# Will this change to a Trainium2 kernel pass its check?

The kernel runs 4 model parts in a row (moonenc, mixerb, ret350, qwenmoe) on the 8 cores of one Trainium2 chip. It is written with Tile and Bass and kept as a source tree under src/, which a build step joins into one file. The check builds it, runs it in the instruction-level simulator with the race detector on, and compares the outputs with a reference. The source before the change passes.

## The change

~~~diff
--- a/src/common/stream.py
+++ b/src/common/stream.py
@@ -7,7 +7,7 @@
     return [(whole, whole[:, w * i : w * i + w], src[:, w * i : w * i + w]) for i in range(n)]
 def columns(whole, src, width):
     return [(whole, whole[:, :, at : at + width], src[:, :, at : at + width]) for at in range(0, whole.shape[2], width)]
-def issue(k, engine, loads, after=None):
+def issue(k, engine, loads, after=None, landed=None):
     at, first = 0, k.streamed
     if after is not None:
         early.take(k, writes=[x for i, (x, _, _) in enumerate(loads) if all(x is not y for y, _, _ in loads[:i])], engine=engine)
@@ -18,7 +18,7 @@
             n += 1
         done = {(k.ring[(first + i) % RING], 16): [loads[at][0]] for i in range(at, n)}
         if after is not None and at == 0:
-            early.take(k, writes=[k.sent[after]], engine=engine)
+            early.take(k, [landed] if landed is not None else (), [k.sent[after]], engine=engine)
         with k.tc.tile_critical(name=f"load{first + at}", done=done):
             for i in range(at, n):
                 engine.dma_start(out=loads[i][1], in_=loads[i][2]).then_inc(k.ring[(first + i) % RING], 16)
--- a/src/mixerb/channels.py
+++ b/src/mixerb/channels.py
@@ -14,7 +14,7 @@
     start(k, t)
     for b in range(NB):
         nc.tensor.matmul(halves(a)[b // 3][:, b % 3], z[:, b * 128 : b * 128 + 128], eye, start=False, stop=False, skip_group_check=True)
-    for n, wait in ((2, (s.dve, 1)), (1, (s.dve, 2)), (1, (s.dve, 3)), (1, (s.dve, 5)), (1, (s.pool, 1))):
+    for n, wait in ((3, (s.dve, 1)), (2, (s.dve, 2)), (2, (s.dve, 3)), (2, (s.dve, 5)), (1, (s.pool, 1))):
         nc.tensor.wait_ge(*wait)
         warm.fill(k, n, 0)
     nc.tensor.wait_ge(s.dve, 6)
@@ -78,20 +78,16 @@
                 lhs, rhs = t["w_c0down"][:, m, b * 128 : b * 128 + 128], t["mhid"][:, m // 6, m % 6]
                 mm = nc.tensor.matmul(outs[j][:, b % 3], lhs, rhs, start=False, stop=m == FB - 1, skip_group_check=True)
         mm.then_inc(s.pe, 1)
-    nc.vector.wait_ge(s.pe, 1)
-    nc.vector.tensor_copy(t["y1T0"], outs[0][:, :, main]).then_inc(s.dve, 1)
-    nc.vector.tensor_copy(t["y1U0"], outs[0][:, :, rest]).then_inc(s.dve, 1)
-    nc.scalar.wait_ge(s.pe, 2)
-    nc.scalar.copy(t["y1T1"], outs[1][:, :, main]).then_inc(s.act, 1)
-    nc.scalar.copy(t["y1U1"], outs[1][:, :, rest]).then_inc(s.act, 1)
     done[s.pe, 2] = [t["mhid"], t["w_c0down"], a.pairs[3][:]]
-    done[s.dve, 1], done[s.dve, 2] = [t["y1T0"]], [t["y1U0"], a.pairs[3][:]]
-    done[s.act, 1], done[s.act, 2] = [t["y1T1"]], [t["y1U1"], a.pairs[3][:]]
+    for j in range(2):
+        nc.scalar.wait_ge(s.pe, j + 1)
+        for i, (n, at) in enumerate((("y1T", main), ("y1U", rest))):
+            nc.scalar.copy(t[f"{n}{j}"], outs[j][:, :, at]).then_inc(s.act, 1)
+            done[s.act, 2 * j + i + 1] = [t[f"{n}{j}"]] + [a.pairs[3][:]] * (i == j == 1)
 def rows(k, s, y, t, done, first):
     nc, a, (pe, act) = k.nc, k.arena, first
     ps = a.bank16(1, 0)[0:OWN, 0 : NB * 128]
-    nc.tensor.wait_ge(y.dve, 2)
-    nc.tensor.wait_ge(y.act, 2)
+    nc.tensor.wait_ge(y.act, 4)
     for n, at in (("y1T", slice(0, MAIN)), ("y1U", slice(MAIN, OWN))):
         for b in range(NB):
             mm = nc.tensor.transpose(ps[at, b * 128 : b * 128 + 128], t[f"{n}{b // 3}"][:, b % 3, :], k.c["ident"])
--- a/src/mixerb/tokens.py
+++ b/src/mixerb/tokens.py
@@ -1,4 +1,4 @@
-from src.common import early
+from src.common import early, warm
 from src.common.types import ACT
 from src.mixerb.config import CH, OWN, TB
 def run(k, s, t):
@@ -16,6 +16,7 @@
             mm.then_inc(s.pe, 1)
             nc.scalar.wait_ge(s.pe, m + 1)
             nc.scalar.activation(t["u"][:, m, :], out, ACT.Gelu_apprx_tanh).then_inc(s.act, 1)
+        warm.fill(k, 2, 3)
         for half in range(2):
             for r in range(4 * half, 4 * half + 4):
                 out = zps[half][:, (r % 4) * CH : (r % 4) * CH + CH]
@@ -24,6 +25,7 @@
                         nc.tensor.wait_ge(s.act, m + 1)
                     mm = nc.tensor.matmul(out, t["w_td0"][:, m, r, :], t["u"][:, m, :], start=r % 4 == 0 and m == 0, stop=m == TB - 1, skip_group_check=True)
             mm.then_inc(s.pe, 1)
+        warm.fill(k, 2, 3).then_inc(s.pe, 1)
         nc.vector.wait_ge(s.pe, 4)
         nc.vector.tensor_copy(t["z"][:, 0 : 4 * CH], zps[0]).then_inc(s.dve, 1)
         nc.scalar.wait_ge(s.pe, 5)
@@ -31,6 +33,7 @@
         done[s.pe, 3] = [t["b_tu0"], t["w_tu0"], t["h_all"], k.c["ident"]]
         done[s.act, 3] = [t["u"], a.pairs[0][:], a.pairs[2][:]]
         done[s.pe, 5] = [t["u"], t["w_td0"], *(p[:] for p in a.pairs[0:3])]
+        done[s.pe, 6] = [k.c["zeros"], a.pairs[3][:]]
         done[s.dve, 1] = [t["z"], a.pairs[1][:]]
         done[s.act, 4] = [t["z"], a.pairs[1][:]]
 
--- a/src/moonenc/run.py
+++ b/src/moonenc/run.py
@@ -25,7 +25,7 @@
 def rest(k, t, w, i, done, fillers):
     early.take(k, [k.c["minus_half"]], [k.c["mv"]])
     out = output.emit(k, k.ticks[0], t, w, done, fillers)
-    ready = normed.emit(k, k.ticks[1], t, out, t["gain"][:, 1, i, :], done, (k.ticks[0].pe, 2), (3, 0, 2, 1), beside=lambda: ffn.start(k, t, i))
+    ready = normed.emit(k, k.ticks[1], t, out, t["gain"][:, 1, i, :], done, (k.ticks[0].pe, 2), (4, 0, 3, 2), beside=lambda: ffn.start(k, t, i))
     return ffn.emit(k, k.ticks[2], t, w, i, done, ready), (k.ticks[2].pe, 4)
 def layer_to_layer(k, t, w, w_next, fillers):
     with ticks.section(k, "encoder") as done:
--- a/src/qwenmoe/attention.py
+++ b/src/qwenmoe/attention.py
@@ -10,6 +10,8 @@
     nc, a = k.nc, k.arena
     ps = [a.bank(i // 2, i % 2)[:, 0 : 128 * (u + 1)] for i, (_, u) in enumerate(UNITS)]
     flips = [a.bank16(*at)[:, 0 : 128 * (u + 1)].rearrange("p (c q) -> p c q", q=128) for at, (_, u) in zip(((2, 0), (2, 1), (0, 0), (0, 1)), UNITS)]
+    project.values(k, j, t, 0)
+    project.keep(k, j, t, 0)
     nc.tensor.wait_ge(j.dve, 25)
     for i, (h, u) in enumerate(UNITS):
         scores(nc, k, t, ps[i], h, u).then_inc(s.pe, 1)
@@ -18,13 +20,11 @@
         total, rstd, bias = t["qsum"][:, i : i + 1], t["qrs"][:, u : u + 1], t["nm"][:, 4 + i : 5 + i]
         nc.gpsimd.wait_ge(s.dve, i + 1)
         nc.gpsimd.tensor_tensor(bias, t["nm"][:, i : i + 1], rstd, op=ALU.mult).then_inc(s.pool, 1)
-        if i == 3:
-            project.keep(k, j, t, 0)
         nc.scalar.wait_ge(s.pool, i + 1)
         nc.scalar.activation(p(t, i), ps[i], ACT.Exp, bias=bias, scale=rstd, accum_out=total).then_inc(s.act, 1)
+    project.values(k, j, t, 1)
     project.keep(k, j, t, 1)
     for u in range(2):
-        project.values(k, j, t, u)
         for i in (2 * u, 2 * u + 1):
             norm(nc, s, t, i)
             flip(nc, k, s, t, flips, i)
--- a/src/ret350/rows.py
+++ b/src/ret350/rows.py
@@ -4,8 +4,8 @@
 def emit(k, s, y, t, y1T, done):
     nc, a = k.nc, k.arena
     sq, ps, each = t["sq"], a.bank(0, 0)[0:1, 0:OWN], NB // 2
-    for j, ready in enumerate((y.dve, y.act)):
-        nc.vector.wait_ge(ready, 1)
+    for j in range(2):
+        nc.vector.wait_ge(y.act, 2 * j + 1)
         nc.vector.tensor_tensor(sq[:, each * j : each * j + each], y1T[j], y1T[j], op=ALU.mult).then_inc(s.dve, 1)
     nc.tensor.wait_ge(s.dve, 2)
     for b in range(RB):
--- a/src/schedule.py
+++ b/src/schedule.py
@@ -58,7 +58,7 @@
         moonenc_load.tables(k, me)
         ret350_load.gaps(k, rt)
         warm.run(k, 11, 3)
-        stream.issue(k, nc.sync, l0[6:], after="qkv0")
+        stream.issue(k, nc.sync, l0[6:], after="qkv0", landed=layers[0]["qkv_all"])
         moonenc_load.biases(k, me)
         columns.load(k, nc.sync, k.rows_of_columns)
         columns.load_own(k, nc.sync, k.rows_of_columns[columns.ROWS - 1 : columns.ROWS], k.ins["mixerb_b_td0"], own)
~~~

## Review

The diff moves project.values(0) and project.keep(0) to the front of the attention code in src/qwenmoe/attention.py, and values(1) to just before keep(1), behind the loop of scores, so PE and copy order around the scores may change. Where are values and keep defined, and which waits name counts in src/qwenmoe?

~~~text
$ grep -rnE 'def (values|keep|emit|run|scores|norm|flip)|project\.|wait_ge\(' src/qwenmoe
src/qwenmoe/output.py:9:def run(k, s, t):
src/qwenmoe/output.py:21:            nc.vector.wait_ge(s.pe, 1 + u)
src/qwenmoe/project.py:5:def emit(k, s, t, done):
src/qwenmoe/project.py:27:        nc.tensor.wait_ge(*ready[b])
src/qwenmoe/project.py:41:    nc.vector.wait_ge(s.pe, 1)
src/qwenmoe/project.py:52:def values(k, s, t, u):
src/qwenmoe/project.py:58:def keep(k, s, t, u):
src/qwenmoe/project.py:59:    k.nc.scalar.wait_ge(s.pe, 4 + u)
src/qwenmoe/project.py:63:    nc.vector.wait_ge(s.pe, pe)
src/qwenmoe/project.py:65:        nc.vector.wait_ge(s.dve, dve + 3 * half)
src/qwenmoe/project.py:68:        nc.vector.wait_ge(s.dve, dve + 3 * half + 2)
src/qwenmoe/rows.py:4:def emit(k, s, t, x, done):
src/qwenmoe/rows.py:8:    nc.tensor.wait_ge(s.dve, 1)
src/qwenmoe/rows.py:13:    nc.vector.wait_ge(s.pe, 1)
src/qwenmoe/rows.py:15:    nc.gpsimd.wait_ge(s.dve, 2)
src/qwenmoe/rows.py:17:    nc.vector.wait_ge(s.pool, 1)
src/qwenmoe/rows.py:18:    nc.vector.wait_ge(s.dve, 2)
src/qwenmoe/rows.py:20:    nc.tensor.wait_ge(s.dve, 3)
src/qwenmoe/rows.py:25:    nc.vector.wait_ge(s.pe, 2)
src/qwenmoe/rows.py:27:    nc.vector.wait_ge(s.dve, 4)
src/qwenmoe/run.py:14:        project.emit(k, k.ticks[2], t, done)
src/qwenmoe/attention.py:9:def emit(k, s, j, t, done):
src/qwenmoe/attention.py:13:    nc.tensor.wait_ge(j.dve, 25)
src/qwenmoe/attention.py:16:        nc.vector.wait_ge(s.pe, i + 1)
src/qwenmoe/attention.py:19:        nc.gpsimd.wait_ge(s.dve, i + 1)
src/qwenmoe/attention.py:22:            project.keep(k, j, t, 0)
src/qwenmoe/attention.py:23:        nc.scalar.wait_ge(s.pool, i + 1)
src/qwenmoe/attention.py:25:    project.keep(k, j, t, 1)
src/qwenmoe/attention.py:27:        project.values(k, j, t, u)
src/qwenmoe/attention.py:33:        nc.tensor.wait_ge(j.act, 7 + u)
src/qwenmoe/attention.py:35:        nc.scalar.wait_ge(s.pe, MIXED[u][1])
src/qwenmoe/attention.py:44:def scores(nc, k, t, ps, h, u):
src/qwenmoe/attention.py:50:def norm(nc, s, t, i):
src/qwenmoe/attention.py:52:    nc.vector.wait_ge(s.act, i + 1)
src/qwenmoe/attention.py:54:    nc.vector.wait_ge(s.dve, P_READY[i] - 1)
src/qwenmoe/attention.py:56:def flip(nc, k, s, t, flips, i):
src/qwenmoe/attention.py:57:    nc.tensor.wait_ge(s.dve, P_READY[i])
src/qwenmoe/attention.py:61:    nc.vector.wait_ge(s.pe, FLIPPED[i])
src/qwenmoe/attention.py:66:    nc.tensor.wait_ge(s.dve, MIXED[u][0])
~~~

The grep answered: values stands at src/qwenmoe/project.py:52 and keep at line 58, keep waits at line 59 for count 4+u, and attention.py:33 waits for j.act 7+u. Following those calls of the diff: which counts, banks and waits does the whole of project.py set, and what guards values once it runs ahead of the wait for j.dve 25?

~~~text
$ cat -n src/qwenmoe/project.py | sed -n '1,75p'
1	from src.common import columns, split
2	from src.common.types import ACT, ALU
3	from src.qwenmoe.config import COLS, NB, OWN, TOKENS
4	ON_ACT = (2, 5, 8, 11, 13, 15)
5	def emit(k, s, t, done):
6	    nc, a, gain = k.nc, k.arena, columns.of(k, "q_a")
7	    src = t["n_all"].rearrange("p r (b t) -> p b r t", b=NB)
8	    rstd, inverse, rest = (t["qrow_all"][:, w].rearrange("p r f -> p (r f)") for w in range(3))
9	    spread, by_token = a.bank(0, 0)[:, 0:TOKENS], a.bank(0, 1)[:, 0:2]
10	    ready, counts = [], [0, 0]
11	    for b in range(2 * NB):
12	        act = b in ON_ACT
13	        dst, x, g = t["hv"][:, b].rearrange("p (r t) -> p r t", t=OWN), src[:, b % NB], gain[:, b : b + 1]
14	        if act:
15	            nc.scalar.activation(dst, x, ACT.Copy, scale=g).then_inc(s.act, 1)
16	        else:
17	            nc.vector.tensor_scalar(dst, x, g, None, op0=ALU.mult).then_inc(s.dve, 1)
18	        counts[act] += 1
19	        ready.append((s.act if act else s.dve, counts[act]))
20	    for b in range(2 * NB):
21	        if b == NB:
22	            split.spread(k, spread, rstd, rest)
23	            for u in range(2):
24	                at = slice(128 * u, 128 * u + 128)
25	                mm = split.column(k, by_token[:, u : u + 1], rstd[:, at], rest[:, at], u == 0)
26	            mm.then_inc(s.pe, 1)
27	        nc.tensor.wait_ge(*ready[b])
28	        for half in range(2):
29	            lhs = t["wq"][:, b, 128 * half : 128 * half + 128]
30	            nc.tensor.matmul(a.bank(2, half)[:, 0:TOKENS], lhs, t["hv"][:, b, :], start=b == 0, stop=False)
31	    for half in range(2):
32	        mm = nc.tensor.matmul(a.bank(2, half)[:, 0:TOKENS], t["b_qk"][:, 0, half, :], inverse, start=False, stop=True)
33	    mm.then_inc(s.pe, 1)
34	    for half in range(2):
35	        out = a.bank(1, half)[:, 0:TOKENS]
36	        for b in range(NB):
37	            lhs = t["wf_k"][:, b, 128 * half : 128 * half + 128]
38	            nc.tensor.matmul(out.rearrange("p (r t) -> p r t", t=OWN), lhs, src[:, b], start=b == 0, stop=False)
39	        mm = nc.tensor.matmul(out, t["b_qk"][:, 1, half, :], inverse, start=False, stop=True)
40	    mm.then_inc(s.pe, 1)
41	    nc.vector.wait_ge(s.pe, 1)
42	    for n in ("qcos", "qsin"):
43	        nc.vector.tensor_tensor(t[n + "_k"], t[n], spread, op=ALU.mult).then_inc(s.dve, 1)
44	    nc.vector.tensor_copy(t["qrs"], by_token).then_inc(s.dve, 1)
45	    turn(nc, s, t, a.bank(2), t["qq"], (t["qcos_s"], t["qsin_s"]), 2, 13)
46	    turn(nc, s, t, a.bank(1), t["qk2"], (t["qcos_k"], t["qsin_k"]), 3, 19)
47	    done[s.pe, 3] = [t["wf_k"], t["wq"], t["b_qk"]]
48	    done[s.pe, 5] = [*(t[n] for n in ("n_all", "raw_v", "hv", "b_v", "qrow_all")), k.c["ones"], *(p[:] for p in a.pairs)]
49	    done[s.act, 8] = [t["n_all"], t["hv"], k.c["cols"], t["qv"], t["qrs"], a.pairs[3][:]]
50	    names = ("n_all", "qk2", "qq", "qcos", "qsin", "qcos_s", "qsin_s", "qcos_k", "qsin_k", "qrs", "qta", "qtb", "hv")
51	    done[s.dve, 25] = [*(t[n] for n in names), k.c["cols"], *(a.pairs[i][:] for i in (0, 1, 2))]
52	def values(k, s, t, u):
53	    ps, at = k.arena.bank(3, u)[:, 0:COLS], slice(u * 128, u * 128 + 128)
54	    k.nc.tensor.matmul(ps, t["qrow_all"][:, 1].rearrange("p r f -> p (r f)")[:, at], t["b_v"], start=True, stop=False)
55	    for b in range(2 * NB):
56	        mm = k.nc.tensor.matmul(ps, t["hv"][:, b, at], t["raw_v"][:, b, :], start=False, stop=b == 2 * NB - 1)
57	    mm.then_inc(s.pe, 1)
58	def keep(k, s, t, u):
59	    k.nc.scalar.wait_ge(s.pe, 4 + u)
60	    k.nc.scalar.activation(t["qv"][:, u, :], k.arena.bank(3, u)[:, 0:COLS], ACT.Copy, scale=t["qrs"][:, u : u + 1]).then_inc(s.act, 1)
61	def turn(nc, s, t, ps, out, tables, pe, dve):
62	    c, sn = tables
63	    nc.vector.wait_ge(s.pe, pe)
64	    for half, last in ((0, ALU.subtract), (1, ALU.add)):
65	        nc.vector.wait_ge(s.dve, dve + 3 * half)
66	        nc.vector.tensor_tensor(t["qta"], ps[:, half, 0:TOKENS], c, op=ALU.mult).then_inc(s.dve, 1)
67	        nc.vector.tensor_tensor(t["qtb"], ps[:, 1 - half, 0:TOKENS], sn, op=ALU.mult).then_inc(s.dve, 1)
68	        nc.vector.wait_ge(s.dve, dve + 3 * half + 2)
69	        nc.vector.tensor_tensor(out[:, half, :], t["qta"], t["qtb"], op=last).then_inc(s.dve, 1)
~~~

project.py showed that values waits for nothing itself, keep waits for s.pe 4+u alone, and keep's scale reads qrs, which DVE writes at line 44 after ten scaled blocks and two table products, thirteenth on s.dve. Hazard: keep(0) may read qrs unordered. From the diff's hunk: what in attention.py orders keep's read of qrs and the bank of pair 3?

~~~text
$ cat -n src/qwenmoe/attention.py | sed -n '1,80p'
1	from src.common import transposes
2	from src.common.types import ACT, ALU, AX
3	from src.qwenmoe import project
4	from src.qwenmoe.config import HEADS
5	UNITS = [(h, u) for u in range(2) for h in range(HEADS)]
6	P_READY = (6, 8, 12, 14)
7	FLIPPED = (5, 6, 8, 9)
8	MIXED = ((10, 7), (18, 10))
9	def emit(k, s, j, t, done):
10	    nc, a = k.nc, k.arena
11	    ps = [a.bank(i // 2, i % 2)[:, 0 : 128 * (u + 1)] for i, (_, u) in enumerate(UNITS)]
12	    flips = [a.bank16(*at)[:, 0 : 128 * (u + 1)].rearrange("p (c q) -> p c q", q=128) for at, (_, u) in zip(((2, 0), (2, 1), (0, 0), (0, 1)), UNITS)]
13	    nc.tensor.wait_ge(j.dve, 25)
14	    for i, (h, u) in enumerate(UNITS):
15	        scores(nc, k, t, ps[i], h, u).then_inc(s.pe, 1)
16	        nc.vector.wait_ge(s.pe, i + 1)
17	        nc.vector.tensor_reduce(t["nm"][:, i : i + 1], ps[i], axis=AX.X, op=ALU.max, negate=True).then_inc(s.dve, 1)
18	        total, rstd, bias = t["qsum"][:, i : i + 1], t["qrs"][:, u : u + 1], t["nm"][:, 4 + i : 5 + i]
19	        nc.gpsimd.wait_ge(s.dve, i + 1)
20	        nc.gpsimd.tensor_tensor(bias, t["nm"][:, i : i + 1], rstd, op=ALU.mult).then_inc(s.pool, 1)
21	        if i == 3:
22	            project.keep(k, j, t, 0)
23	        nc.scalar.wait_ge(s.pool, i + 1)
24	        nc.scalar.activation(p(t, i), ps[i], ACT.Exp, bias=bias, scale=rstd, accum_out=total).then_inc(s.act, 1)
25	    project.keep(k, j, t, 1)
26	    for u in range(2):
27	        project.values(k, j, t, u)
28	        for i in (2 * u, 2 * u + 1):
29	            norm(nc, s, t, i)
30	            flip(nc, k, s, t, flips, i)
31	        for i in (2 * u, 2 * u + 1):
32	            copy(nc, s, t, flips, i)
33	        nc.tensor.wait_ge(j.act, 7 + u)
34	        mix(nc, a, s, t, u)
35	        nc.scalar.wait_ge(s.pe, MIXED[u][1])
36	        nc.scalar.copy(t[f"mix{u}"], a.bank(3, u)[:, 0 : HEADS * 128]).then_inc(s.act, 1)
37	    done[s.act, 5] = [t["mix0"]]
38	    done[s.pool, 4] = [t["nm"], t["qrs"]]
39	    done[s.act, 6] = [t["nm"], t["qrs"], t["p"], t["qsum"], t["mix1"], *(x[:] for x in a.pairs)]
40	    done[s.pe, 10] = [*(t[n] for n in ("qq", "qk2", "mask", "p", "p0", "p1", "qv")), k.c["ident"], *(x[:] for x in a.pairs)]
41	    done[s.dve, 18] = [*(t[n] for n in ("nm", "qsum", "p", "p0", "p1")), *(x[:] for x in a.pairs)]
42	def p(t, i):
43	    return t["p"][:, i, 0 : 128 * (i // 2 + 1)]
44	def scores(nc, k, t, ps, h, u):
45	    rows, n = slice(64 * h, 64 * h + 64), 128 * (u + 1)
46	    for half in range(2):
47	        q, key = t["qq"][rows, half, u * 128 : u * 128 + 128], t["qk2"][rows, half, 0:n]
48	        nc.tensor.matmul(ps, q, key, start=half == 0, stop=False, skip_group_check=True)
49	    return nc.tensor.matmul(ps[:, n - 128 : n], k.c["ident"], t["mask"], start=False, stop=True, skip_group_check=True)
50	def norm(nc, s, t, i):
51	    total = t["qsum"][:, i : i + 1]
52	    nc.vector.wait_ge(s.act, i + 1)
53	    nc.vector.reciprocal(total, total).then_inc(s.dve, 1)
54	    nc.vector.wait_ge(s.dve, P_READY[i] - 1)
55	    nc.vector.tensor_scalar(p(t, i), p(t, i), total, None, op0=ALU.mult).then_inc(s.dve, 1)
56	def flip(nc, k, s, t, flips, i):
57	    nc.tensor.wait_ge(s.dve, P_READY[i])
58	    transposes.blocks(nc, flips[i], p(t, i), k.c["ident"], 128).then_inc(s.pe, 1)
59	def copy(nc, s, t, flips, i):
60	    h, u = UNITS[i]
61	    nc.vector.wait_ge(s.pe, FLIPPED[i])
62	    nc.vector.tensor_copy(t["p0"][:, h, u * 128 : u * 128 + 128], flips[i][:, 0, :]).then_inc(s.dve, 1)
63	    if u == 1:
64	        nc.vector.tensor_copy(t["p1"][:, h, :], flips[i][:, 1, :]).then_inc(s.dve, 1)
65	def mix(nc, a, s, t, u):
66	    nc.tensor.wait_ge(s.dve, MIXED[u][0])
67	    for h in range(HEADS):
68	        out, cols = a.bank(3, u)[:, 128 * h : 128 * h + 128], slice(128 * h, 128 * h + 128)
69	        parts = [(t["qv"][:, 0, cols], t["p0"][:, h, u * 128 : u * 128 + 128])] + [(t["qv"][:, 1, cols], t["p1"][:, h, :])] * u
70	        for i, (v, pT) in enumerate(parts):
71	            mm = nc.tensor.matmul(out, v, pT, start=h == 0 and i == 0, stop=i == u, skip_group_check=True)
72	    mm.then_inc(s.pe, 1)
~~~

The first grep placed project.emit at src/qwenmoe/run.py:14. Does run.py put both emits in one critical section, with no fence between them that would order DVE's write of qrs ahead of the Scalar read in keep(0)?

~~~text
$ cat -n src/qwenmoe/run.py | sed -n '1,50p'
1	from src.common import early, exchange, ticks
2	from src.qwenmoe import attention, output, project, rows
3	def rows_out(k, t, x, done):
4	    rows.emit(k, k.ticks[1], t, x, done)
5	def send_rows(k, t, x):
6	    exchange.gather(k, "n", t["n_all"], x.rearrange("p b t -> p (b t)"), "R p f -> S p R f")
7	def send_norms(k, t):
8	    exchange.gather(k, "nr", t["qrow_all"], t["qrow"].rearrange("p w f -> p (w f)"), "R p (w f) -> S p w R f", sizes={"w": 3})
9	def residual_out(k, t, y2):
10	    exchange.gather(k, "res", k.res, y2[32:64, :], "R p f -> S R p f")
11	    output.residual(k, t)
12	def attend(k, t):
13	    with ticks.section(k, "qwen_heads") as done:
14	        project.emit(k, k.ticks[2], t, done)
15	        attention.emit(k, k.ticks[4], k.ticks[2], t, done)
16	    for h in range(2):
17	        exchange.gather(k, f"mix{h}", t[f"mix{h}_all"], t[f"mix{h}"], "R p f -> S p R f")
18	def finish(k, t):
19	    output.run(k, k.ticks[2], t)
20	    sends = []
21	    for u in range(2):
22	        dst, land = k.outs[3][u * 128 : u * 128 + 128, :].rearrange("p (r n) -> p r n", r=8), t[f"y3_{u}_all"]
23	        slot = lambda r, land=land: land if r is None else land[:, r, :]
24	        sends.append((f"y3_{u}", slot, t[f"y3_{u}"], [(dst, land)]))
25	    exchange.to_rank0(k, sends)
26	    pairs = [x[:] for x in k.arena.pairs]
27	    early.take(k, [t[n] for n in ("raw_v", "raw_q", "raw", "qw_o", "wf_k", "wq")], [*pairs, k.c["mv"], t["p"]], engine=k.nc.sync)
28	    exchange.store(k, sends)
~~~

In attention.py line 13 was PE's wait for j.dve 25 ahead of values, line 23's pool wait stood before keep(0), and run.py lines 13 to 15 hold both emits in one section with no fence between. Hazard two is the diff's warm.fill and landed use. How do warm.fill and early.take order accesses in src/common?

~~~text
$ grep -rnE 'def (fill|run|take|section|spread|column|issue)|wait_ge|zeros|tile_critical|return |yield' src/common
src/common/norm.py:10:    nc.vector.wait_ge(s.dve, dve)
src/common/norm.py:12:    nc.vector.wait_ge(s.dve, dve + 1)
src/common/norm.py:14:    nc.gpsimd.wait_ge(s.dve, dve + 2)
src/common/norm.py:18:    k.nc.vector.wait_ge(s.pool, pool)
src/common/norm.py:24:    return slice(x.start_partition(), x.start_partition() + x.shape[0])
src/common/norm.py:25:def columns(k, s, ps, squares, col, scale, eps, pe, dve, pool, spare):
src/common/norm.py:31:    nc.vector.wait_ge(s.pe, pe + 1)
src/common/norm.py:33:    nc.gpsimd.wait_ge(s.dve, dve + 1)
src/common/norm.py:35:    nc.vector.wait_ge(s.pool, pool + 1)
src/common/norm.py:38:    nc.tensor.wait_ge(s.dve, dve + 2)
src/common/warm.py:1:def run(k, count, pair, half=1):
src/common/warm.py:2:    with k.tc.tile_critical(name="warm", done={(k.warm, 1): [k.c["zeros"], k.arena.pairs[pair][:]]}):
src/common/warm.py:4:def fill(k, count, pair, half=1):
src/common/warm.py:5:    moving = k.c["zeros"].unsqueeze(1).to_broadcast([128, 4, 128])
src/common/warm.py:8:        mm = k.nc.tensor.matmul(out, k.c["zeros"], moving, start=True, stop=True)
src/common/warm.py:9:    return mm
src/common/arena.py:28:        return flat[:] if len(shape) == 2 else split(flat[:], shape[1:])
src/common/arena.py:35:        return out
src/common/arena.py:38:        return split(t[:], [2, 512]) if half is None else t[:, half * 512 : half * 512 + 512]
src/common/arena.py:40:        return self.bank(pair, half).bitcast(BF16)
src/common/arena.py:44:    return ap.rearrange(f"p ({' '.join(names)}) -> p {' '.join(names)}", **sizes)
src/common/split.py:5:    nc.vector.wait_ge(s.dve, dve + 1)
src/common/split.py:7:def column(k, out, hi, lo, start):
src/common/split.py:10:    return k.nc.tensor.matmul(out, lo, one, start=False, stop=True, skip_group_check=True)
src/common/split.py:11:def spread(k, out, hi, lo):
src/common/split.py:14:    return k.nc.tensor.matmul(out, ones, lo, start=False, stop=True)
src/common/stream.py:4:    return [tc.alloc_semaphore(f"ring{i}") for i in range(RING)]
src/common/stream.py:7:    return [(whole, whole[:, w * i : w * i + w], src[:, w * i : w * i + w]) for i in range(n)]
src/common/stream.py:8:def columns(whole, src, width):
src/common/stream.py:9:    return [(whole, whole[:, :, at : at + width], src[:, :, at : at + width]) for at in range(0, whole.shape[2], width)]
src/common/stream.py:10:def issue(k, engine, loads, after=None):
src/common/stream.py:22:        with k.tc.tile_critical(name=f"load{first + at}", done=done):
src/common/early.py:1:def take(k, reads=(), writes=(), engine=None):
src/common/early.py:15:            last = k.nc.scalar.copy(x[first], k.c["zeros"][row, 0:1] if len(x.shape) == 2 else k.c["zeros"][row, 0:1].unsqueeze(2))
src/common/early.py:18:    return last
src/common/consts.py:4:    return [
src/common/consts.py:7:        ("zeros", [128, 128], BF16),
src/common/consts.py:18:    nc.gpsimd.memset(c["zeros"], 0.0)
src/common/consts.py:28:    return c["ident"][0:rows, lo:hi].unsqueeze(2).to_broadcast([rows, hi - lo, width])
src/common/transposes.py:7:    return last
(54 lines in all)
~~~

Hazard one depends on how the simulator judges accesses that no semaphore orders, and those lines of src/qwenmoe did not show it. Following the qrs write at project.py line 44 and the read at line 60: where do the docs state what the race detector treats as ordered?

~~~text
$ grep -rnE '[Rr]ace.?detect|happens.before|vector clock|race condition|data race' docs
(library or docs, not printed)
~~~

docs/trainium-docs/memories/02-psum.md line 206 speaks of two engines' unordered accesses to one PSUM bank and quadrant, which the detector reports as PsumBankConflict; it did not show an activation's scale operand. In lib, which file holds the race detector? The landed question stays open, since the src/common grep gave single matching lines and not the body of early.take.

~~~text
$ grep -rnE 'class \w*(Race|PsumBank)\w*|def \w*(race|happens|ordered)\w*|happens.before' lib/concourse
(library or docs, not printed)
~~~

The src/common grep showed warm.fill at src/common/warm.py:4 with no wait inside, and early.take at src/common/early.py:1, but not which tile early.take waits on. From the schedule hunk: which lines of src/ write or name qkv_all, k.sent and after, so that landed can be placed against its producer?

~~~text
$ grep -rnE 'qkv_all|k\.sent|y\.dve|y\.act|qkv0|stream\.issue|def gather' src
src/mixerb/channels.py:93:    nc.tensor.wait_ge(y.dve, 2)
src/mixerb/channels.py:94:    nc.tensor.wait_ge(y.act, 2)
src/schedule.py:36:    landing = [w[n] for w in layers for n in ("qkv_all", "mix_all")] + [mx["h_all"], mx["z_all"], rt["hr0_all"], rt["hr1_all"], rt["po0_all"], rt["po1_all"], rt["ms_all"]]
src/schedule.py:49:        stream.issue(k, nc.sync, l0[0:6])
src/schedule.py:61:        stream.issue(k, nc.sync, l0[6:], after="qkv0")
src/schedule.py:71:        stream.issue(k, nc.sync, l1, after="heads0")
src/schedule.py:79:        stream.issue(k, nc.sync, lm[0:7], after="qkv1")
src/schedule.py:83:        stream.issue(k, nc.sync, lm[7:12], after="heads1")
src/schedule.py:92:        stream.issue(k, nc.sync, lm[12:13], after="rows")
src/schedule.py:97:        stream.issue(k, nc.sync, lm[13:] + lr["w_k"] + lr["w_q"] + lr["w_v"] + lr["w_g"] + lr["w_o"], after="chans")
src/schedule.py:113:        stream.issue(k, nc.sync, lr["w_up"] + raw_k + lr["w_down0"], after="ms")
src/schedule.py:116:        stream.issue(k, nc.sync, lr["w_down1"] + raw_q, after="po1")
src/schedule.py:130:        stream.issue(k, nc.sync, raw_v + qwenmoe_load.weight(k, qw, "w_o", "qw_o"), after="n")
src/ret350/rows.py:7:    for j, ready in enumerate((y.dve, y.act)):
src/common/stream.py:21:            early.take(k, writes=[k.sent[after]], engine=engine)
src/common/exchange.py:4:LANES = ["qkv0", "heads0", "qkv1", "heads1", "rows", "chans", "hr0", "hr1", "ms", "po0", "po1", "n", "nr", "mix0", "mix1", "y0", "y1", "y2", "res", "y3_0", "y3_1"]
src/common/exchange.py:9:def gather(k, lane, out, src, pattern, sizes=None):
src/common/exchange.py:12:    k.sent[lane] = src
src/common/exchange.py:17:    k.sent[lane] = src
src/moonenc/turn.py:6:    src = w["qkv_all"][:, :, 0 : 2 * HEAD].rearrange("p c (q e) -> p c q e", q=2)
src/moonenc/turn.py:33:    done[s.dve, 4] = [w["qkv_all"], t["t1"], t["t2"], t["turn_c"], t["turn_s"]]
src/moonenc/turn.py:36:    done[s.act, 3] = [w["qkv_all"], t["qk"], t["qT"], a.pairs[0][:]]
src/moonenc/plan.py:42:    ("qkv_all", [128, CHUNKS, BLOCK], BF16),
src/moonenc/run.py:18:    exchange.scatter(k, f"qkv{i}", w["qkv_all"], t["qkv"].rearrange("p h e -> p (h e)"), how, sizes={"i": 16})
src/moonenc/attention.py:31:            lhs, v = t["pT"][:, j, 128 * i : 128 * i + 128], w["qkv_all"][:, j, 2 * HEAD : 3 * HEAD + 1]
src/moonenc/attention.py:86:    done[s.pe, 16] = [w["qkv_all"], t["qT"], t["kT"], t["diag"], t["pT"], k.c["ones"], *(p[:] for p in a.pairs)]
~~~

The lib grep pointed to lib/concourse/race_detector.pyi, RaceDetector at line 112. The src grep placed qkv_all's scatter at moonenc/run.py:18 and landing at schedule.py:36. Following the diff's landed argument: is the qkv0 exchange issued before schedule.py line 61, and what stands behind it on nc.sync?

~~~text
$ cat -n src/schedule.py | sed -n '30,85p'
30	        self.rows = exchange.ring_of_rows(self.nc)
31	        self.res = self.nc.dram_tensor("res", [8, 32, 1024], BF16)[:, :, :]
32	def run(tc, ins, outs):
33	    k = Kernel(tc, ins, outs)
34	    me, layers = moonenc_plan.place(k.arena)
35	    mx, rt, qw = mixerb_plan.place(k.arena), ret350_plan.place(k.arena), qwenmoe_plan.place(k.arena)
36	    landing = [w[n] for w in layers for n in ("qkv_all", "mix_all")] + [mx["h_all"], mx["z_all"], rt["hr0_all"], rt["hr1_all"], rt["po0_all"], rt["po1_all"], rt["ms_all"]]
37	    landing += [qw["n_all"], qw["qrow_all"], qw["mix0_all"], qw["mix1_all"], qw["y3_0_all"], qw["y3_1_all"], k.res, *k.rows]
38	    with tc.manual_schedule(), exchange.enter(tc, landing) as k.cc:
39	        nc, own = k.nc, moonenc_config.SEGMENTS
40	        l0, l1 = (moonenc_load.weights(k, w, i) for i, w in enumerate(layers))
41	        lm = mixerb_load.weights(k, mx)
42	        lr = ret350_load.weights(k, rt)
43	        nc.vector.memset(k.c["first"], 0.0)
44	        k.pid, at_act = nc.sync.partition_id(), nc.scalar.partition_id()
45	        tables.load(k, ACT.Exp)
46	        moonenc_load.tokens(k, (nc.sync, nc.scalar), (k.pid, at_act), me["x16"])
47	        moonenc_load.gains(k, nc.scalar, me)
48	        ret350_load.decay(k, nc.scalar, rt)
49	        stream.issue(k, nc.sync, l0[0:6])
50	        moonenc_load.turns(k, nc.sync, me)
51	        k.half = nc.vector.partition_id() % 2
52	        consts.build(nc, k.c)
53	        ret350_load.iotas(k, rt)
54	        consts.build_late(nc, k.c)
55	        warm.run(k, 6, 3)
56	        moonenc.start(k, me, layers[0])
57	        k.half_pool = nc.gpsimd.partition_id() % 2
58	        moonenc_load.tables(k, me)
59	        ret350_load.gaps(k, rt)
60	        warm.run(k, 11, 3)
61	        stream.issue(k, nc.sync, l0[6:], after="qkv0")
62	        moonenc_load.biases(k, me)
63	        columns.load(k, nc.sync, k.rows_of_columns)
64	        columns.load_own(k, nc.sync, k.rows_of_columns[columns.ROWS - 1 : columns.ROWS], k.ins["mixerb_b_td0"], own)
65	        ret350_load.small(k, rt)
66	        moonenc.heads_out(k, me, layers[0], 0)
67	        warm.run(k, 16, 3)
68	        ret350_load.fade(k, rt, (0, 1, 2))
69	        tables.load(k, ACT.Gelu_apprx_tanh)
70	        early.look(k, 1)
71	        stream.issue(k, nc.sync, l1, after="heads0")
72	        mixerb_load.small(k, mx)
73	        qwenmoe_load.small(k, qw)
74	        moonenc.layer_to_layer(k, me, *layers, fillers=0)
75	        tables.load(k, ACT.Exp)
76	        ret350_load.fade(k, rt, (3,))
77	        warm.run(k, 9, 3)
78	        columns.turn(k, k.rows_of_columns)
79	        stream.issue(k, nc.sync, lm[0:7], after="qkv1")
80	        moonenc.heads_out(k, me, layers[1], 1)
81	        tables.load(k, ACT.Gelu_apprx_tanh)
82	        ret350_load.turns(k, rt)
83	        stream.issue(k, nc.sync, lm[7:12], after="heads1")
84	        with ticks.section(k, "encoder_mixer") as done:
85	            y0, ready = moonenc.rest(k, me, layers[1], 1, done, fillers=6)
~~~

Of the race detector file that the lib grep pointed to, the grep matched class lines 41, 42, 44 and 112; which accesses it reports is still not shown. Following that grep to lib/concourse/race_detector.pyi: does its stub state that order comes from semaphores and program order, rather than from the simulated clock?

~~~text
$ cat -n lib/concourse/race_detector.pyi | sed -n '1,80p'
(library or docs, not printed)
~~~

The schedule grep and src/common/early.py:1 named early.take, used with engine=nc.sync by the landed change, but its body has not been shown. Following the call in the diff's stream.py hunk: what instruction does early.take place on nc.sync for a read?

~~~text
$ cat -n src/common/early.py | sed -n '1,25p'
1	def take(k, reads=(), writes=(), engine=None):
2	    engine = engine or k.nc.gpsimd
3	    if reads:
4	        engine.keepalive_nop([engine.lower_ap(x) for x in reads])
5	    if writes:
6	        engine.clobber_nop([engine.lower_ap(x) for x in writes])
7	def look(k, *pairs, act=False):
8	    for i in pairs:
9	        (k.nc.scalar.copy if act else k.nc.vector.tensor_copy)(k.c["seen"][0:1, act : act + 1], k.arena.bank(i, 0)[0:1, 0:1])
10	def touch(k, *tensors, act=False):
11	    for x in tensors:
12	        row = slice(x.start_partition(), x.start_partition() + 1)
13	        first = (slice(0, 1),) * len(x.shape)
14	        if act:
15	            last = k.nc.scalar.copy(x[first], k.c["zeros"][row, 0:1] if len(x.shape) == 2 else k.c["zeros"][row, 0:1].unsqueeze(2))
16	        else:
17	            last = k.nc.vector.memset(x[first], 0.0)
18	    return last
~~~

The grep over src showed channels.py lines 93 and 94 and ret350/rows.py line 7 as the readers of y.dve and y.act, with no other match. For the diff's channels.py hunk: which bank-0 users share the section with the changed fills?

~~~text
$ cat -n src/mixerb/channels.py | sed -n '1,80p'
1	from src.common import columns, norm, transposes, warm
2	from src.common.consts import pick
3	from src.common.types import ACT, ALU
4	from src.mixerb.config import EPS, FB, GROUPS, MAIN, NB, OWN
5	def normed(k, s, t, done):
6	    nc, a = k.nc, k.arena
7	    x2, gains, biases, bias = t["x2"], columns.of(k, "m_c"), columns.of(k, "mb_c"), columns.of(k, "own")[0:OWN]
8	    flips = [a.bank16(0, j)[:, 0 : 3 * OWN].rearrange("p (b t) -> p b t", t=OWN) for j in range(2)]
9	    z, eye = t["z_all"].rearrange("p r c -> p (r c)"), k.c["ident"][0:OWN, 0:OWN]
10	    nc.vector.scalar_tensor_tensor(x2, z, bias, t["xm"], op0=ALU.add, op1=ALU.add).then_inc(s.dve, 1)
11	    nc.vector.wait_ge(s.dve, 1)
12	    norm.moments(k, s, [x2[:, 0:384], x2[:, 384:768]], EPS, 1)
13	    norm.apply(k, s, x2, t["hm2"], 1)
14	    start(k, t)
15	    for b in range(NB):
16	        nc.tensor.matmul(halves(a)[b // 3][:, b % 3], z[:, b * 128 : b * 128 + 128], eye, start=False, stop=False, skip_group_check=True)
17	    for n, wait in ((2, (s.dve, 1)), (1, (s.dve, 2)), (1, (s.dve, 3)), (1, (s.dve, 5)), (1, (s.pool, 1))):
18	        nc.tensor.wait_ge(*wait)
19	        warm.fill(k, n, 0)
20	    nc.tensor.wait_ge(s.dve, 6)
21	    for j in range(2):
22	        transposes.blocks(nc, flips[j], t["hm2"][:, 384 * j : 384 * j + 384], k.c["ident"], 128).then_inc(s.pe, 1)
23	    for b in range(NB):
24	        g, c = gains[:, b : b + 1], biases[:, b : b + 1]
25	        if b < 3:
26	            nc.vector.wait_ge(s.pe, 1)
27	            nc.vector.tensor_scalar(t["hmT"][:, b, :], flips[0][:, b, :], g, c, op0=ALU.mult, op1=ALU.add).then_inc(s.dve, 1)
28	        else:
29	            nc.scalar.wait_ge(s.pe, 2)
30	            nc.scalar.activation(t["hmT"][:, b, :], flips[1][:, b - 3, :], ACT.Identity, bias=c, scale=g).then_inc(s.act, 1)
31	    done[s.dve, 9] = [t["z_all"], t["xm"], x2, k.c["stats"], k.c["mv"], k.c["cols"], t["hm2"], t["hmT"], a.pairs[0][:]]
32	    done[s.act, 3] = [t["hmT"], k.c["cols"], a.pairs[0][:]]
33	    done[s.pool, 1] = [k.c["mv"], k.c["minus_half"]]
34	    done[s.pe, 2] = [*(t[n] for n in ("hm2", "xm", "z_all", "b_c0up", "b_c0down", "b_td")), *(k.c[n] for n in ("ident", "ones", "zeros")), a.pairs[0][:]]
35	def start(k, t):
36	    nc, a = k.nc, k.arena
37	    for g, (lo, hi) in enumerate(GROUPS):
38	        nc.tensor.matmul(hidden(a)[g], t["b_c0up"], pick(k.c, 128, lo, hi, OWN), start=True, stop=False, skip_group_check=True)
39	    for b in range(NB):
40	        out, cols = halves(a)[b // 3][:, b % 3], slice(b * 128, b * 128 + 128)
41	        parts = ((t["xm"][:, cols], k.c["ident"][0:OWN, 0:OWN]), (t["b_c0down"][:, cols], k.c["ones"][0:1, 0:OWN]), (k.c["ones"][0:1, :], t["b_td"]))
42	        for i, (lhs, rhs) in enumerate(parts):
43	            nc.tensor.matmul(out, lhs, rhs, start=b % 3 == 0 and i == 0, stop=False, skip_group_check=True)
44	    warm.fill(k, 6, 0)
45	def hidden(a):
46	    return [a.bank(1 + g // 2, g % 2)[:, 0 : 6 * OWN].rearrange("p (m t) -> p m t", t=OWN) for g in range(4)]
47	def up(k, s, n, t, done):
48	    nc, a = k.nc, k.arena
49	    ready = {b: (n.dve, 7 + b) if b < 3 else (n.act, b - 2) for b in range(NB)}
50	    def product(g, m, b, last):
51	        out, lhs = hidden(a)[g][:, m - GROUPS[g][0]], t["w_c0up"][:, b, m * 128 : m * 128 + 128]
52	        return nc.tensor.matmul(out, lhs, t["hmT"][:, b, :], start=False, stop=last, skip_group_check=True)
53	    for g, (lo, hi) in enumerate(GROUPS):
54	        if g == 0:
55	            for b in (0, 3, 1, 4, 2, 5):
56	                nc.tensor.wait_ge(*ready[b])
57	                for m in range(lo, hi):
58	                    mm = product(g, m, b, b == 5)
59	        else:
60	            for m in range(lo, hi):
61	                for b in range(NB):
62	                    mm = product(g, m, b, b == NB - 1)
63	        mm.then_inc(s.pe, 1)
64	        nc.scalar.wait_ge(s.pe, g + 1)
65	        nc.scalar.activation(t["mhid"][:, g], hidden(a)[g], ACT.Gelu_apprx_tanh).then_inc(s.act, 1)
66	    done[s.pe, 4] = [t["hmT"], t["w_c0up"], a.pairs[1][:], a.pairs[2][:]]
67	    done[s.act, 4] = [t["mhid"], a.pairs[1][:], a.pairs[2][:]]
68	def halves(a):
69	    return [a.bank(3, j)[:, 0 : 3 * OWN].rearrange("p (b t) -> p b t", t=OWN) for j in range(2)]
70	def down(k, s, u, t, done):
71	    nc, a = k.nc, k.arena
72	    outs, main, rest = halves(a), slice(0, MAIN), slice(MAIN, OWN)
73	    for j in range(2):
74	        for m in range(FB):
75	            if j == 0 and m % 6 == 0:
76	                nc.tensor.wait_ge(u.act, m // 6 + 1)
77	            for b in range(3 * j, 3 * j + 3):
78	                lhs, rhs = t["w_c0down"][:, m, b * 128 : b * 128 + 128], t["mhid"][:, m // 6, m % 6]
79	                mm = nc.tensor.matmul(outs[j][:, b % 3], lhs, rhs, start=False, stop=m == FB - 1, skip_group_check=True)
80	        mm.then_inc(s.pe, 1)
~~~

The line 4 of early.py sets a nop for landed, with moonenc.start at schedule.py 56 ahead of line 61; the stub did not show how order is judged; channels.py line 44 already fills bank pair 0. One open question is whether the check reports keep(0)'s read of qrs, the unordered access that the new order leaves.

## Verdict

1. The change puts project.values(0) and keep(0) ahead of the wait for j.dve 25 (attention.py line 13), and values(1) and keep(1) behind the loop of scores. It also adds fills, a landed wait, and Scalar copies in down.
2. Heaviest risk: keep(0) reads t["qrs"] as scale on Scalar (project.py line 60). DVE writes qrs at line 44, as s.dve 13: ten scaled blocks (16 less the six in ON_ACT), two table products, then the copy.
3. Before: keep(0) stood at i == 3, behind Scalar's wait for s.pool 3. Pool waited for attention's s.dve, incremented by DVE after qrs. PE's values also stood behind j.dve 25.
4. Now: Scalar waits for s.pe 4 (line 59). PE reaches 4 after line 27's waits, at most s.dve 10 and s.act 6. Run.py lines 13 to 15 keep both emits in one section. Nothing read orders s.dve 13 before keep(0): it should fire as a data race on qrs, even if DVE likely finishes first in time. keep(1) stays covered by the pool waits.
5. landed adds a keepalive nop on nc.sync (early.py line 4); moonenc.start at schedule.py line 56 precedes it. Whether the queue behind it can block was not fully read: open, likely harmless.
6. y.dve has two readers, both changed; y.act 1, 3 and 4 match the four copies.
7. The fills in tokens.py on pair 3 and in moonenc remain open, likely harmless. How the detector judges order was not seen in the stub lines that were read.

Forecast: data race.

## The check

~~~text
tile_stack_moonenc_mixerb_ret350_qwenmoe.py: 49 modules, 1984 lines
E   concourse.bass_interp.WorkerRaceCondition: Worker process crashed during simulation: 1 (exit code 1), 2 (exit code 1), 3 (exit code 1), 4 (exit code 1), 5 (exit code 1), 6 (exit code 1), 7 (exit code 1), 8 (exit code 1)
E   Worker 1 raised bass_rust.RaceCondition: Single-core race (core 0)
E   READ(timed_kernel/qrs_254) without proper synchronization with prior op WRITE(timed_kernel/qrs_254) which is DVE instruction #241, but this READ is only synchronized with DVE instructions through #238.
E   Prior Instruction I-5177 : DVE TensorCopy out=[dt.float32@timed_kernel/qrs_254_set:[[2, 128], [1, 2]]] in=[dt.float32@pair0_set+512:[[1024, 128], [1, 2]]]  update:S[dve2]++1 layer=timed_kernel
E   Current Instruction I-5218 : ACT Activation wait:S[DVE_88]>=50 out=[dt.bfloat16@timed_kernel/qv_260_set:[[512, 128], [1, 256]]] in=[dt.float32@pair3_set:[[1024, 128], [1, 256]], 0, dt.float32@timed_kernel/qrs_254_set:[[2, 128], [1, 1]], 0] func=ActivationFunctionType.Copy  update:S[act2]++1 layer=timed_kernel
E   Prior WRITE AP: PhysicalAccessPattern(ap=[[2, 128], [1, 2]], offset=0, dtype=dt.float32, dynamic_ap_info=None, memref='timed_kernel/qrs_254', memsetref='timed_kernel/qrs_254_set', shape_register=None, bass_ap=None)
E   Current READ AP: PhysicalAccessPattern(ap=[[2, 128], [1, 1]], offset=0, dtype=dt.float32, dynamic_ap_info=None, memref='timed_kernel/qrs_254', memsetref='timed_kernel/qrs_254_set', shape_register=None, bass_ap=None)
E   Shadow view of prior WRITE:1916
E   Shadow view of current READ:1956
E   Prior Instruction Traceback:
E     File "test_sim_stack_moonenc_mixerb_ret350_qwenmoe.py", line 1161, in test_tile_stack_moonenc_mixerb_ret350_qwenmoe
E       _rtest()
E     File "test_sim_stack_moonenc_mixerb_ret350_qwenmoe.py", line 867, in test_tile_stack_moonenc_mixerb_ret350_qwenmoe
E       _ret = tile_stack_moonenc_mixerb_ret350_qwenmoe_kernel(tc, ins, outs)
E     File "src/main.py:8, in tile_stack_moonenc_mixerb_ret350_qwenmoe_kernel
E       schedule__run(tc, ins, outs)
E     File "src/schedule.py:137, in schedule__run
E       qwenmoe_run__attend(k, qw)
E     File "src/qwenmoe/run.py:14, in qwenmoe_run__attend
E       qwenmoe_project__emit(k, k.ticks[2], t, done)
E     File "src/qwenmoe/project.py:44, in qwenmoe_project__emit
E       nc.vector.tensor_copy(t["qrs"], by_token).then_inc(s.dve, 1)
E   Current Instruction Traceback:
E     File "test_sim_stack_moonenc_mixerb_ret350_qwenmoe.py", line 1161, in test_tile_stack_moonenc_mixerb_ret350_qwenmoe
E       _rtest()
E     File "test_sim_stack_moonenc_mixerb_ret350_qwenmoe.py", line 867, in test_tile_stack_moonenc_mixerb_ret350_qwenmoe
E       _ret = tile_stack_moonenc_mixerb_ret350_qwenmoe_kernel(tc, ins, outs)
E     File "src/main.py:8, in tile_stack_moonenc_mixerb_ret350_qwenmoe_kernel
E       schedule__run(tc, ins, outs)
E     File "src/schedule.py:137, in schedule__run
E       qwenmoe_run__attend(k, qw)
E     File "src/qwenmoe/run.py:15, in qwenmoe_run__attend
E       qwenmoe_attention__emit(k, k.ticks[4], k.ticks[2], t, done)
E     File "src/qwenmoe/attention.py:14, in qwenmoe_attention__emit
E       qwenmoe_project__keep(k, j, t, 0)
E     File "src/qwenmoe/project.py:60, in qwenmoe_project__keep
E       k.nc.scalar.activation(t["qv"][:, u, :], k.arena.bank(3, u)[:, 0:qwenmoe_config__COLS], common_types__ACT.Copy, scale=t["qrs"][:, u : u + 1]).then_inc(s.act, 1)
E   caused by RuntimeError: in instruction I-5218: OpDebugInfo(OpDebugInfoData { op_name: None, tensorizer_id: None, filename: Some("tile_stack_moonenc_mixerb_ret350_qwenmoe.py"), lineno: Some(1168), bass_funcname: Some("qwenmoe_project__keep"), kernel_name: Some("test_tile_stack_moonenc_mixerb_ret350_qwenmoe:timed_kernel"), 
E   (The other workers' errors are in this exception's `raised`, and on stderr.)
1 failed
~~~

## Finding the cause

The check answered the open question: the race on qrs fired, with DVE instruction 241 written and only 238 ordered, three apart, as s.dve 13 against 10. Following project.py line 60 in the traceback: do the lines of src/qwenmoe/project.py still show one wait in keep, and does the split code's wait stand in that file?

~~~text
$ grep -rnE 'wait_ge|then_inc|def ' src/qwenmoe/project.py
5:def emit(k, s, t, done):
15:            nc.scalar.activation(dst, x, ACT.Copy, scale=g).then_inc(s.act, 1)
17:            nc.vector.tensor_scalar(dst, x, g, None, op0=ALU.mult).then_inc(s.dve, 1)
26:            mm.then_inc(s.pe, 1)
27:        nc.tensor.wait_ge(*ready[b])
33:    mm.then_inc(s.pe, 1)
40:    mm.then_inc(s.pe, 1)
41:    nc.vector.wait_ge(s.pe, 1)
43:        nc.vector.tensor_tensor(t[n + "_k"], t[n], spread, op=ALU.mult).then_inc(s.dve, 1)
44:    nc.vector.tensor_copy(t["qrs"], by_token).then_inc(s.dve, 1)
52:def values(k, s, t, u):
57:    mm.then_inc(s.pe, 1)
58:def keep(k, s, t, u):
59:    k.nc.scalar.wait_ge(s.pe, 4 + u)
60:    k.nc.scalar.activation(t["qv"][:, u, :], k.arena.bank(3, u)[:, 0:COLS], ACT.Copy, scale=t["qrs"][:, u : u + 1]).then_inc(s.act, 1)
61:def turn(nc, s, t, ps, out, tables, pe, dve):
63:    nc.vector.wait_ge(s.pe, pe)
65:        nc.vector.wait_ge(s.dve, dve + 3 * half)
66:        nc.vector.tensor_tensor(t["qta"], ps[:, half, 0:TOKENS], c, op=ALU.mult).then_inc(s.dve, 1)
67:        nc.vector.tensor_tensor(t["qtb"], ps[:, 1 - half, 0:TOKENS], sn, op=ALU.mult).then_inc(s.dve, 1)
68:        nc.vector.wait_ge(s.dve, dve + 3 * half + 2)
69:        nc.vector.tensor_tensor(out[:, half, :], t["qta"], t["qtb"], op=last).then_inc(s.dve, 1)
~~~

The traceback names attention.py line 14 and project.py line 60, and a second hazard stays open: bank pair 3 of values. Following the message's pair3 operand: which lines of src/qwenmoe place bank 3 or name pair 3?

~~~text
$ grep -rnE 'bank(16)?\(3|pairs\[3\]|pairs\]|"qrs"' src/qwenmoe
src/qwenmoe/project.py:44:    nc.vector.tensor_copy(t["qrs"], by_token).then_inc(s.dve, 1)
src/qwenmoe/project.py:49:    done[s.act, 8] = [t["n_all"], t["hv"], k.c["cols"], t["qv"], t["qrs"], a.pairs[3][:]]
src/qwenmoe/project.py:50:    names = ("n_all", "qk2", "qq", "qcos", "qsin", "qcos_s", "qsin_s", "qcos_k", "qsin_k", "qrs", "qta", "qtb", "hv")
src/qwenmoe/project.py:53:    ps, at = k.arena.bank(3, u)[:, 0:COLS], slice(u * 128, u * 128 + 128)
src/qwenmoe/project.py:60:    k.nc.scalar.activation(t["qv"][:, u, :], k.arena.bank(3, u)[:, 0:COLS], ACT.Copy, scale=t["qrs"][:, u : u + 1]).then_inc(s.act, 1)
src/qwenmoe/plan.py:19:    ("qrs", [128, 2], F32),
src/qwenmoe/run.py:26:    pairs = [x[:] for x in k.arena.pairs]
src/qwenmoe/attention.py:20:        total, rstd, bias = t["qsum"][:, i : i + 1], t["qrs"][:, u : u + 1], t["nm"][:, 4 + i : 5 + i]
src/qwenmoe/attention.py:36:        nc.scalar.copy(t[f"mix{u}"], a.bank(3, u)[:, 0 : HEADS * 128]).then_inc(s.act, 1)
src/qwenmoe/attention.py:38:    done[s.pool, 4] = [t["nm"], t["qrs"]]
src/qwenmoe/attention.py:39:    done[s.act, 6] = [t["nm"], t["qrs"], t["p"], t["qsum"], t["mix1"], *(x[:] for x in a.pairs)]
src/qwenmoe/attention.py:68:        out, cols = a.bank(3, u)[:, 128 * h : 128 * h + 128], slice(128 * h, 128 * h + 128)
~~~

The grep answered: keep holds the one wait at project.py line 59, for s.pe, and no split wait stands in that file. The other bank-3 users in attention.py are mix (line 68) and the copy at line 36; mix follows line 33's wait for j.act 7 + u. Does a wait for s.dve 13 ahead of keep(0) let the changed kernel pass?

The message names a READ of qrs by a Scalar activation (keep, project.py line 60, called at attention.py line 14) that is ordered with DVE through instruction 238, while DVE instruction 241, the tensor_copy at project.py line 44, writes qrs. On s.dve these are counts 10 and 13: 10 scaled blocks (16 less 6 in ON_ACT), 2 table products at line 43, then the copy. The changed attention.py puts values(0) and keep(0) before PE's wait for j.dve 25. Keep's wait for s.pe 4 therefore brings only the order from line 27. Before the change, keep(0) at i == 3 came after Scalar's wait for the third pool product, which itself followed DVE's later work.

~~~diff
--- a/src/qwenmoe/attention.py
+++ b/src/qwenmoe/attention.py
@@ -11,6 +11,7 @@
     ps = [a.bank(i // 2, i % 2)[:, 0 : 128 * (u + 1)] for i, (_, u) in enumerate(UNITS)]
     flips = [a.bank16(*at)[:, 0 : 128 * (u + 1)].rearrange("p (c q) -> p c q", q=128) for at, (_, u) in zip(((2, 0), (2, 1), (0, 0), (0, 1)), UNITS)]
     project.values(k, j, t, 0)
+    nc.scalar.wait_ge(j.dve, 13)
     project.keep(k, j, t, 0)
     nc.tensor.wait_ge(j.dve, 25)
     for i, (h, u) in enumerate(UNITS):
~~~

The race on qrs should disappear, since Scalar waits for DVE's thirteenth increment before keep(0), and DVE reaches it after s.pe 1, so no cycle arises. The kernel likely passes; the tokens fills on pair 3 and the landed wait are still unproven.

~~~text
tile_stack_moonenc_mixerb_ret350_qwenmoe.py: 49 modules, 1985 lines
Relative error of output 0 in the simulator: 4.362e-03
Relative error of output 1 in the simulator: 5.190e-03
Relative error of output 2 in the simulator: 7.404e-03
Relative error of output 3 in the simulator: 8.104e-03
1 passed
~~~

## Why

The changed src/qwenmoe/attention.py places project.values(0) and project.keep(0) ahead of PE's wait for j.dve 25. In keep(0), Scalar waits for s.pe 4 and reads qrs as its scale (project.py lines 59 and 60). DVE writes qrs at line 44, its thirteenth s.dve increment, while PE's waits at line 27 reach s.dve 10. The first run raised RaceCondition: DVE instruction 241 wrote qrs, and the read was ordered with DVE through 238. Adding nc.scalar.wait_ge(j.dve, 13) before keep(0), with the rest of the change kept, passed, which isolates the missing order.

Here keep(0)'s read of qrs failed with Scalar ordered behind s.dve no further than 10, and held behind count 13 or later: through the pool waits before the change, through j.dve 13 in the version that passed.

Read before the verdict: src/qwenmoe/project.py:1-75, src/qwenmoe/attention.py:1-80, src/qwenmoe/run.py:1-50, src/schedule.py:30-85, lib/concourse/race_detector.pyi:1-80, src/common/early.py:1-25, src/mixerb/channels.py:1-80.
